# Will this change to a Trainium2 kernel pass its check?

The kernel runs 3 model parts in a row (cnx2, whispe, mpt1b) on the 8 cores of one Trainium2 chip. It is written with Tile and Bass and kept as a source tree under src/, which a build step joins into one file. The check builds it, runs it in the instruction-level simulator with the race detector on, and compares the outputs with a reference. The source before the change passes.

## The change

~~~diff
--- a/src/cnx2/plan.py
+++ b/src/cnx2/plan.py
@@ -3,7 +3,7 @@
 from concourse.expressions_rust import smax, smin
 from src.cnx2.config import C, F, G, HALO, HID, OWN, ROWS, T, TAPS
 from src.common import columns, rows
-from src.common.state import BF, F32, P, spread
+from src.common.state import BF, F32, P, spread, whole
 TAP_VECTORS = ("cnx2_taps0",)
 VECTORS = ("cnx2_g_a0", "cnx2_b_a0", "cnx2_b_up0", "cnx2_grn0")
 def plan(p):
@@ -36,21 +36,24 @@
     p.add("c_yt", [P, C], BF, "attn", "oproj")
 def front_loads(k):
     first = smin(smax(k.pid * OWN - HALO, 0), T - ROWS)
-    k.stream.load(k.t("c_x")[:], k.ins["cnx2_x"][bass.ds(first, ROWS), :])
     shift = np.array([[3.0]] + [[0.0]] * 6 + [[-3.0]], np.float32)
     table = k.nc.inline_tensor(shift, name="cnx2_shift")
-    k.stream.load(k.t("c_shift")[:], spread(table[bass.ds(k.pid, 1), :], [P, 1]))
+    return [
+        whole(k, "c_x", k.ins["cnx2_x"][bass.ds(first, ROWS), :]),
+        whole(k, "c_shift", spread(table[bass.ds(k.pid, 1), :], [P, 1])),
+    ]
 def up_loads(k):
-    k.stream.load(k.t("c_wup")[:], k.ins["cnx2_w_up0"][:, :].rearrange("(g p) f -> p g f", p=P))
+    return [whole(k, "c_wup", k.ins["cnx2_w_up0"][:, :].rearrange("(g p) f -> p g f", p=P))]
 def scale_loads(k):
-    k.stream.load(k.t("c_ls")[:], spread(k.ins["cnx2_ls0"][:].unsqueeze(0), [P, C]))
-    k.stream.load(k.t("c_lrow")[:], k.ins["cnx2_b_down0"][:].unsqueeze(0))
+    return [
+        whole(k, "c_ls", spread(k.ins["cnx2_ls0"][:].unsqueeze(0), [P, C])),
+        whole(k, "c_lrow", k.ins["cnx2_b_down0"][:].unsqueeze(0)),
+    ]
 def down_loads(k):
-    k.stream.load(k.t("c_wdn")[:], k.ins["cnx2_w_down0"][:, :].rearrange("(f p) c -> p f c", p=P))
+    return [whole(k, "c_wdn", k.ins["cnx2_w_down0"][:, :].rearrange("(f p) c -> p f c", p=P))]
 def residual_loads(k):
-    x = k.ins["cnx2_x"]
-    for at, i in enumerate((4, 5, 4, 5, 0, 1, 2, 3)):
-        k.stream.load(k.t("c_xr")[16 * at : 16 * at + 16, :], x[bass.ds(k.pid * 16 + 128 * i, 16), :])
+    x, r = k.ins["cnx2_x"], k.t("c_xr")
+    return [[(r, r[16 * at : 16 * at + 16, :], x[bass.ds(k.pid * 16 + 128 * i, 16), :]) for at, i in enumerate((4, 5, 4, 5, 0, 1, 2, 3))]]
 def views(k, names):
     v = [k.ins[n] for n in names]
     return [x[:].rearrange("(n p) -> n p", p=P) if len(x.shape) == 1 else x[:, :].rearrange("j (g p) -> (j g) p", p=P) for x in v]
--- a/src/cnx2/up.py
+++ b/src/cnx2/up.py
@@ -9,8 +9,7 @@
         tiles = [(2 * wave + a, n, k.bank(4 * wave + 2 * a + n, [P, N], F32, "up")) for a in range(2) for n in range(2)]
         for chunk in range(2):
             if wave == 0 and chunk == 1:
-                k.stream.after(last)
-                window()
+                window(last)
             for f, n, ps in tiles:
                 for i in range(4):
                     g = 4 * chunk + i
--- a/src/common/columns.py
+++ b/src/common/columns.py
@@ -3,11 +3,15 @@
     p.add(f"{name}_rows", [rows, P], BF, "start", "norm0")
     p.add(f"{name}_b", [P, rows], BF, "start", last)
     p.add(f"{name}_f", [P, rows], F32, "start", last)
+def copies(k, name, vectors):
+    rows, at, out = k.t(f"{name}_rows"), 0, []
+    for v in vectors:
+        out.append((rows, rows[at : at + v.shape[0], :], v))
+        at += v.shape[0]
+    return out
 def load(k, name, vectors, engine):
-    rows, at = k.t(f"{name}_rows"), 0
-    for v in vectors:
-        engine.dma_start(rows[at : at + v.shape[0], :], v)
-        at += v.shape[0]
+    for _, out, src in copies(k, name, vectors):
+        engine.dma_start(out, src)
 def turn(k, name, vectors, bank):
     rows = k.t(f"{name}_rows")
     total = sum(v.shape[0] for v in vectors)
--- a/src/common/consts.py
+++ b/src/common/consts.py
@@ -1,6 +1,6 @@
 import numpy as np
 from concourse import bass, mybir
-from src.common.state import BF, F32, P
+from src.common.state import BF, F32, P, whole
 EQ = mybir.AluOpType.is_equal
 def plan(p):
     p.add("ident", [P, P], BF, "start", "end")
@@ -43,12 +43,14 @@
         for j in range(8):
             b[r, 8 * r + j, j] = 1
     return q.reshape(P, 4, 64), h.reshape(P, 2, 8), b
-def load(k):
+def loads(k):
     q, h, b = pick_tables()
     both = np.concatenate([q.reshape(P, 256), h.reshape(P, 16)], axis=1)
-    k.stream.load(k.t("pick_f")[:], k.nc.inline_tensor(both, name="pick_table")[:, :])
     table = k.nc.inline_tensor(b, name="pick_b_table")
-    k.stream.load(k.t("pick_b")[:], table[bass.ds(k.pid, 1), :, :].rearrange("o b j -> (o b) j"))
+    return [
+        whole(k, "pick_f", k.nc.inline_tensor(both, name="pick_table")[:, :]),
+        whole(k, "pick_b", table[bass.ds(k.pid, 1), :, :].rearrange("o b j -> (o b) j")),
+    ]
 def cast(k):
     k.dve.tensor_copy(k.t("pick_q")[:].rearrange("p i n -> p (i n)"), k.t("pick_f")[:, :256])
     k.dve.tensor_copy(k.t("pick_h")[:].rearrange("p h j -> p (h j)"), k.t("pick_f")[:, 256:])
--- a/src/common/filler.py
+++ /dev/null
@@ -1,11 +0,0 @@
-class Filler:
-    def __init__(self):
-        self.steps = []
-    def add(self, *steps):
-        self.steps += steps
-    def take(self, n=1):
-        for _ in range(min(n, len(self.steps))):
-            self.steps.pop(0)()
-    def rest(self):
-        self.take(len(self.steps))
-
--- a/src/common/state.py
+++ b/src/common/state.py
@@ -15,6 +15,9 @@
         return self.arena.get(name)
     def bank(self, first, shape, dtype=F32, name="ps"):
         return self.arena.bank(first, shape, dtype, name)
+def whole(k, name, src):
+    t = k.t(name)
+    return [(t, t[:], src)]
 def spread(ap, shape):
     return ap.broadcast_to(list(shape))
 
--- a/src/common/stream.py
+++ b/src/common/stream.py
@@ -1,14 +1,21 @@
 from concourse import mybir
 SYNC = mybir.DependencyInfo(mybir.DependencyClass.Sync, mybir.DependencyReason.DATA)
+RING = 32
+PER_COPY = 16
 class Stream:
     def __init__(self, k):
-        self.k, self.gate = k, None
-    def after(self, instruction):
-        self.gate = instruction
-    def load(self, tile, src):
-        d = self.k.sp.dma_start(tile, src)
-        if self.gate is not None:
-            self.k.tc.add_manual_dep(d.ins, self.gate.ins.name, SYNC, reason="window of the stream")
-            self.gate = None
-        return d
+        self.k, self.turn = k, 0
+        self.ring = [k.tc.alloc_semaphore(f"stream_{i}") for i in range(RING)]
+    def window(self, name, entries, after=None):
+        done = {}
+        with self.k.tc.tile_critical(name=f"stream_{name}", done=done) as section:
+            if after is not None:
+                self.k.tc.add_manual_dep(section, after.ins.name, SYNC, reason="window of the stream")
+            for copies in entries:
+                sem = self.ring[self.turn % RING]
+                self.turn += 1
+                for _, out, src in copies:
+                    self.k.sp.dma_start(out, src).then_inc(sem, PER_COPY)
+                tiles = list({id(t): t for t, _, _ in copies}.values())
+                done[(sem, PER_COPY * len(copies))] = tiles
 
--- a/src/mpt1b/plan.py
+++ b/src/mpt1b/plan.py
@@ -1,18 +1,18 @@
 from src.common import columns
-from src.common.state import BF, F32, P
+from src.common.state import BF, F32, P, whole
 from src.mpt1b.config import B, CHUNKS, COLS, E, G, HPC, PAIRS, PAST, RUN
 VECTORS = ("mpt1b_g_a",)
 ROWS = 2 * G
 def plan(p):
-    p.add("m_wraw", [P, 2 * G, 3, COLS], BF, "attn", "norm3")
-    p.add("m_w", [P, G, 3, COLS], BF, "oproj", "qkv3")
-    p.add("m_wtmp", [P, 3, COLS], F32, "oproj", "norm3")
-    p.add("m_wo", [P, 2 * G, COLS], BF, "ffn", "oproj3")
+    p.add("m_wraw", [P, 2 * G, 3, COLS], BF, "down", "qkv")
+    p.add("m_w", [P, G, 3, COLS], BF, "turn", "qkv3")
+    p.add("m_wtmp", [P, 3, COLS], F32, "turn", "qkv")
+    p.add("m_wo", [P, 2 * G, COLS], BF, "oproj", "oproj3")
     turned = (("start", "norm0", "norm0"), ("start", "norm0", "norm0"), ("up", "grn", "grn"), ("up", "norm1", "turn"))
     for i, (loaded, begin, end) in enumerate(turned):
         p.add(f"m_k{i}", [P, CHUNKS // 4, RUN, E], BF, loaded, end)
         p.add(f"m_kT{i}", [E, PAIRS // 4, PAST], BF, begin, "scores")
-        p.add(f"m_v{i}", [P, PAIRS // 4, E], BF, "ffn", "mix")
+        p.add(f"m_v{i}", [P, PAIRS // 4, E], BF, "attn", "mix")
     p.add("m_slope", [PAIRS, 1], BF, "start", "norm0")
     p.add("m_nslope", [PAIRS, 1], F32, "start", "norm0")
     p.add("m_alibi", [PAIRS, PAST + 1], F32, "start", "scores")
@@ -32,17 +32,15 @@
     p.add("m_own", [B, COLS], BF, "oproj3", "end")
 def key_loads(k, quarters):
     past = k.ins["mpt1b_k_past"][:, :, :, :].flatten().rearrange("(q c p j e) -> q p c j e", q=4, p=P, j=RUN, e=E)
-    for i in quarters:
-        k.stream.load(k.t(f"m_k{i}")[:], past[i])
+    return [whole(k, f"m_k{i}", past[i]) for i in quarters]
 def weight_loads(k):
-    w = k.ins
-    for i, n in enumerate("qkv"):
-        k.stream.load(k.t("m_wraw")[:, :, i, :], w[f"mpt1b_w_{n}"][:, :].rearrange("(g p) f -> p g f", p=P))
-def value_loads(k):
-    for i in range(4):
-        k.stream.load(k.t(f"m_v{i}")[:], k.ins["mpt1b_v_past"][i * B // 4 : (i + 1) * B // 4, :, :, :].rearrange("b h s e -> s (b h) e"))
+    w = k.t("m_wraw")
+    return [[(w, w[:, :, i, :], k.ins[f"mpt1b_w_{n}"][:, :].rearrange("(g p) f -> p g f", p=P)) for i, n in enumerate("qkv")]]
+def value_loads(k, quarters):
+    past = k.ins["mpt1b_v_past"]
+    return [whole(k, f"m_v{i}", past[i * B // 4 : (i + 1) * B // 4, :, :, :].rearrange("b h s e -> s (b h) e")) for i in quarters]
 def project_loads(k):
-    k.stream.load(k.t("m_wo")[:], k.ins["mpt1b_w_o"][:, :].rearrange("(g p) f -> p g f", p=P))
+    return [whole(k, "m_wo", k.ins["mpt1b_w_o"][:, :].rearrange("(g p) f -> p g f", p=P))]
 def views(k):
     return [k.ins[v][:].rearrange("(n p) -> n p", p=P) for v in VECTORS]
 
--- a/src/schedule.py
+++ b/src/schedule.py
@@ -3,7 +3,6 @@
 from src.cnx2 import plan as cplan
 from src.common import columns, consts, deliver, exchange, gains, rows
 from src.common.arena import Arena, Plan
-from src.common.filler import Filler
 from src.common.state import Ctx
 from src.mpt1b import kcache, mix, scores
 from src.mpt1b import oproj as moproj
@@ -50,18 +49,14 @@
     taps_v, cv, wv = cplan.views(k, cplan.TAP_VECTORS), cplan.views(k, cplan.VECTORS), wplan.views(k) + mplan.views(k)
     columns.load(k, "ct", taps_v, k.act)
     k.pid = k.sp.partition_id()
-    cplan.front_loads(k)
+    k.stream.window("front", cplan.front_loads(k) + cplan.up_loads(k) + mplan.key_loads(k, (0, 1)))
     consts.make(k)
     conv.offsets(k)
     consts.warm(k, 8, 6)
     columns.load(k, "cv", cv, k.act)
     kcache.slopes(k, k.act)
-    cplan.up_loads(k)
-    columns.load(k, "wm", wv, k.sp)
-    mplan.key_loads(k, (0, 1))
-    consts.load(k)
-    cplan.residual_loads(k)
-    cplan.scale_loads(k)
+    small = consts.loads(k) + cplan.residual_loads(k) + cplan.scale_loads(k) + [columns.copies(k, "wm", wv)]
+    k.stream.window("small", small)
     (taps,), (taps_b,) = columns.turn(k, "ct", taps_v, 7)
     diagonals = conv.diagonals(k, taps, taps_b)
     next(diagonals)
@@ -86,10 +81,9 @@
 def first_layer(k, x, c_grn, keys):
     alternate(keys[:16])
     consts.warm(k, 4, 6)
-    def window():
-        cplan.down_loads(k)
-        mplan.key_loads(k, (2, 3))
-        wplan.attention_loads(k)
+    def window(after):
+        loads = cplan.down_loads(k) + mplan.key_loads(k, (2, 3)) + wplan.attention_loads(k)
+        k.stream.window("up", loads, after)
     up.up(k, pieces(k.t("rx_a"), 2, 96), window, lambda: finish.bias_rows(k))
     consts.table(k, EXP)
     y0 = finish.begin(k, slice(64, 128), (6, 7))
@@ -104,8 +98,7 @@
         for i in range(4):
             first = down.down(k, part, half, i, i, i)
             if half == i == 0:
-                k.stream.after(first)
-                wplan.project_loads(k)
+                k.stream.window("down", mplan.weight_loads(k), first)
         x.scatter_rows(recv[:, half, :, :].rearrange("p i c -> p (i c)"), part[:, half, :, :].rearrange("p i c -> p (i c)"))
     return y0
 def second_layer(k, x, y0, vectors, keys):
@@ -128,14 +121,24 @@
     gather_groups(k, x, h1T, k.t("w_h1"))
     for half, ps in enumerate(y0):
         k.act.copy(k.t("c_y0")[OWN, 512 * half : 512 * half + 512], ps)
-    alternate(keys[25:])
+    joins = mqkv.joins(k, m_g)
+    for i, step in enumerate(keys[25:]):
+        step("act")
+        if i < 4:
+            joins.pop(0)()
+    x.scatter_rows(recvt.rearrange("p h i c -> p (h i c)"), partt[:].rearrange("p h i c -> p (h i c)"))
     x.gather_rows(k.t("rx_y0")[:], k.t("c_y0")[64:80, :])
-    x.scatter_rows(recvt.rearrange("p h i c -> p (h i c)"), partt[:].rearrange("p h i c -> p (h i c)"))
     consts.warm(k, 8, 5)
-    qkv.qkv(k, h1T)
-    wplan.forward_loads(k)
-    mplan.weight_loads(k)
+    last = qkv.project(k, h1T)
+    joins.pop(0)()
+    joins.pop(0)()
+    k.stream.window("attn", wplan.project_loads(k) + wplan.forward_loads(k) + mplan.value_loads(k, (0, 1)), last)
+    qkv.finish(k)
     qkv.turn_v(k, 5)
+    yt = finish.begin(k, slice(0, 32), (2, 3))
+    for half in range(2):
+        finish.sums(k, yt, half, recvt[:, half, :, :])
+        k.act.copy(k.t("c_yt")[64:96, 512 * half : 512 * half + 512], yt[half])
     attn.attend(k)
     x.scatter(k.t("rx_mix")[:], k.t("w_mix")[:].rearrange("p s a t -> p s (a t)"))
     k.pool.tensor_copy(k.t("c_y0")[LOW, :], k.t("rx_y0")[LOW, :])
@@ -144,25 +147,19 @@
     x2 = oproj.begin(k, (0, 1))
     for step in gains.scale(k, k.t("w_wup"), g_m):
         step()
-    yt = finish.begin(k, slice(0, 32), (2, 3))
-    for half in range(2):
-        finish.sums(k, yt, half, recvt[:, half, :, :])
-        k.act.copy(k.t("c_yt")[64:96, 512 * half : 512 * half + 512], yt[half])
-    oproj.project(k, x2, k.t("rx_mix"))
-    fill = Filler()
-    fill.add(*mqkv.joins(k, m_g))
-    fill.take(2)
+    for step in joins:
+        step()
+    deliver.rows(k, x, "tx_0", k.t("c_y0"), 4, k.outs[0][:512, :])
+    deliver.rows(k, x, "tx_1", k.t("c_yt"), 2, k.outs[0][512:, :])
+    last = oproj.project(k, x2, k.t("rx_mix"))
+    k.stream.window("oproj", mplan.value_loads(k, (2, 3)) + mplan.project_loads(k), last)
     n = rows.normalize(k, "w_n2", x2, slice(0, 128), 1e-5)
     rows.turn(k, n, slice(0, 128), (4, 5), [(k.t("w_h2c"), LOW), (k.t("w_h2o"), OWN)])
-    gather_groups(k, x, pieces(k.t("rx_b"), 2, 64), k.t("w_h2o"))
     ffn.up_crit(k, (2, 3))
     oproj.keep(k, x2)
-    fill.take(1)
     ffn.down_crit(k, 6)
     x.scatter_tokens(k.t("rx_crit")[:], k.t("w_partc")[:])
-    deliver.rows(k, x, "tx_0", k.t("c_y0"), 4, k.outs[0][:512, :])
-    deliver.rows(k, x, "tx_1", k.t("c_yt"), 2, k.outs[0][512:, :])
-    fill.take(1)
+    gather_groups(k, x, pieces(k.t("rx_b"), 2, 64), k.t("w_h2o"))
     y1c = wfinish.begin(k, (0, 1), 0, 8, k.t("pick_b")[:])
     wfinish.crit_sums(k, y1c, k.t("rx_crit")[:])
     n = rows.normalize(k, "w_n3", y1c, slice(0, 8), 1e-5)
@@ -172,16 +169,11 @@
     k.dve.tensor_copy(k.t("w_y1c")[:, 512:1024], y1c[1])
     rows.turn(k, k.t("w_y1c")[:], slice(0, 8), (6, 7), [(n3T[:, 1, :, :], slice(0, 8))])
     x.gather(k.t("rx_n3")[:].rearrange("p r a t -> p r (a t)"), n3T[:].rearrange("p a g j -> p (a g j)"))
-    fill.rest()
 def last_part(k, x):
     h2T, part = pieces(k.t("rx_b"), 2, 64), k.t("w_part")
     recv = k.t("rx_c")[:].rearrange("p (h i c) -> p h i c", h=2, i=4)
     for f in range(4):
-        last = ffn.up(k, f, h2T, 2 + f % 2)
-        if f == 0:
-            k.stream.after(last)
-            mplan.value_loads(k)
-            mplan.project_loads(k)
+        ffn.up(k, f, h2T, 2 + f % 2)
     consts.table(k, EXP)
     n3 = k.t("rx_n3")
     mqkv.qkv(k, n3, 6)
--- a/src/whispe/attn.py
+++ b/src/whispe/attn.py
@@ -14,37 +14,37 @@
     m = k.t("w_m")
     k.dve.tensor_reduce(m[:, 0, i : i + 1], ps[:], AX, MAX, negate=True)
     k.act.activation(k.t("w_p")[:, t, h, :], ps[:], EXP, bias=m[:, 0, i : i + 1], accum_out=m[:, 1, i : i + 1])
-def divide(k, i):
-    t, h = STEPS[i]
-    p, m = k.t("w_p")[:, t, h, :], k.t("w_m")
-    k.dve.reciprocal(m[:, 2, i : i + 1], m[:, 1, i : i + 1])
-    k.dve.tensor_scalar(p, p, m[:, 2, i : i + 1], None, MUL)
 def turn(k, i):
     t, h = STEPS[i]
     ps = k.bank(5 + i % 2, [P, R, P], BF, "turn")
     for r in range(R):
         k.pe.transpose(ps[:, r, :], k.t("w_p")[:, t, h, r * P : (r + 1) * P], k.t("ident")[:])
     (k.dve.tensor_copy if i % 4 == 3 else k.act.copy)(k.t("w_pT")[:, t, h, :, :], ps[:])
-def mix(k, t):
-    v, pT, out = k.t("w_v"), k.t("w_pT"), k.t("w_mix")
-    ps = k.bank(7, [P, P], F32, "mix")
-    for h in range(HPC):
-        at = slice(h * E, h * E + E)
-        for r in range(R):
-            k.pe.matmul(ps[at, :], v[:, r, at], pT[:, t, h, r, :], start=r == 0, stop=r == R - 1)
-    k.dve.tensor_copy(out[:, :, 1, 16 * t : 16 * t + 16], ps[:].rearrange("p (s q) -> p s q", q=16))
+def mix(k, i, ps):
+    t, h = STEPS[i]
+    at, m = slice(h * E, h * E + E), k.t("w_m")
+    for r in range(R):
+        k.pe.matmul(ps[:, at], k.t("w_pT")[:, t, h, r, :], k.t("w_v")[:, r, at], start=r == 0, stop=r == R - 1)
+    k.dve.reciprocal(m[:, 2, i : i + 1], m[:, 1, i : i + 1])
+    k.dve.tensor_scalar(k.t("w_rows")[:, t, at], ps[:, at], m[:, 2, i : i + 1], None, MUL)
+def place(k, t):
+    out = k.t("w_mix")
+    ps = k.bank(3, [P, P], BF, "mixT")
+    k.pe.transpose(ps[:], k.t("w_rows")[:, t, :], k.t("ident")[:])
+    k.act.copy(out[:, :, 1, 16 * t : 16 * t + 16], ps[:].rearrange("p (s q) -> p s q", q=16))
     if t == 0:
-        k.dve.tensor_copy(k.t("w_mixc")[:], ps[:, 0:64])
-        k.pool.tensor_copy(out[:, :, 0, :], spread(k.t("w_mixc")[:].unsqueeze(1), [P, 8, 64]))
+        k.act.copy(out[:, :, 0, :], spread(ps[:, 0:64].unsqueeze(1), [P, 8, 64]))
 def attend(k):
     n = len(STEPS)
-    for i in range(n + 2):
+    for i in range(n + 5):
         if i < n:
             exponent(k, i, scores(k, i))
-        if 1 <= i <= n:
-            divide(k, i - 1)
-        if i >= 2:
+        if 2 <= i < n + 2:
             turn(k, i - 2)
-            if i % 2:
-                mix(k, (i - 2) // 2)
+        if 3 <= i < n + 3:
+            if (i - 3) % HPC == 0:
+                rows = k.bank((7, 2)[(i - 3) // HPC % 2], [P, P], F32, "mix")
+            mix(k, i - 3, rows)
+        if i >= 5 and (i - 5) % HPC == HPC - 1:
+            place(k, (i - 5) // HPC)
 
--- a/src/whispe/oproj.py
+++ b/src/whispe/oproj.py
@@ -12,7 +12,8 @@
     w = k.t("w_wo")
     for h, ps in enumerate(halves):
         for r in range(8):
-            k.pe.matmul(ps, mix[:, r, :], w[:, r, 512 * h : 512 * h + 512], start=False, stop=r == 7)
+            last = k.pe.matmul(ps, mix[:, r, :], w[:, r, 512 * h : 512 * h + 512], start=False, stop=r == 7)
+    return last
 def keep(k, halves):
     for h, ps in enumerate(halves):
         k.act.copy(k.t("w_x2")[:, 512 * h : 512 * h + 512], ps)
--- a/src/whispe/plan.py
+++ b/src/whispe/plan.py
@@ -1,17 +1,17 @@
 from src.common import columns, rows
-from src.common.state import BF, F32, P
+from src.common.state import BF, F32, P, whole
 from src.whispe.config import C, F, G, HID, HPC, OWN, R, T
 VECTORS = ("whispe_g_a", "whispe_b_a", "whispe_g_m", "whispe_b_m", "whispe_b_q", "whispe_b_k", "whispe_b_v", "whispe_b_up")
 ROWS = 4 * G + 3 + F
 def plan(p):
     p.add("w_wqkv", [P, G, 3, P], BF, "up", "qkv")
-    p.add("w_wo", [P, 8, C], BF, "down", "oproj")
+    p.add("w_wo", [P, 8, C], BF, "qkv", "oproj")
     p.add("w_wup", [P, G, HID], BF, "qkv", "ffn")
     p.add("w_wdn", [P, F, C], BF, "qkv", "mix")
     p.add("w_bqkv", [P, 3], F32, "start", "qkv")
     p.add("w_bup", [P, F], F32, "start", "ffn")
-    p.add("w_bo", [1, C], BF, "down", "oproj")
-    p.add("w_bd", [1, C], BF, "down", "end")
+    p.add("w_bo", [1, C], BF, "qkv", "oproj")
+    p.add("w_bd", [1, C], BF, "qkv", "end")
     rows.plan(p, "w_n1", "norm1", "norm1")
     p.add("w_h1", [P, G, OWN], BF, "norm1", "qkv")
     for n in "qkv":
@@ -20,8 +20,8 @@
     p.add("w_m", [P, 3, HPC * R], F32, "attn", "attn")
     p.add("w_p", [P, R, HPC, T], BF, "attn", "attn")
     p.add("w_pT", [P, R, HPC, R, P], BF, "attn", "attn")
+    p.add("w_rows", [P, R, P], BF, "attn", "attn")
     p.add("w_mix", [P, 8, 2, OWN], BF, "attn", "oproj")
-    p.add("w_mixc", [P, OWN], BF, "attn", "attn")
     p.add("w_x2", [P, C], F32, "oproj", "end")
     rows.plan(p, "w_n2", "norm2", "norm2")
     p.add("w_h2c", [P, G, OWN], BF, "norm2", "crit")
@@ -35,17 +35,19 @@
     p.add("w_part", [P, 2, 4, 512], BF, "scores", "end")
     p.add("w_y1", [P, C], BF, "end", "end")
 def attention_loads(k):
-    w = k.ins
-    for i, n in enumerate("qkv"):
-        k.stream.load(k.t("w_wqkv")[:, :, i, :], w[f"whispe_w_{n}"][:, :].rearrange("(g p) f -> p g f", p=P))
+    w = k.t("w_wqkv")
+    return [[(w, w[:, :, i, :], k.ins[f"whispe_w_{n}"][:, :].rearrange("(g p) f -> p g f", p=P)) for i, n in enumerate("qkv")]]
 def project_loads(k):
-    k.stream.load(k.t("w_wo")[:], k.ins["whispe_w_o"][:, :].rearrange("(r p) c -> p r c", p=P))
-    for t, n in (("w_bo", "whispe_b_o"), ("w_bd", "whispe_b_down")):
-        k.stream.load(k.t(t)[:], k.ins[n][:].unsqueeze(0))
+    return [
+        whole(k, "w_wo", k.ins["whispe_w_o"][:, :].rearrange("(r p) c -> p r c", p=P)),
+        whole(k, "w_bo", k.ins["whispe_b_o"][:].unsqueeze(0)),
+        whole(k, "w_bd", k.ins["whispe_b_down"][:].unsqueeze(0)),
+    ]
 def forward_loads(k):
-    w = k.ins
-    k.stream.load(k.t("w_wup")[:], w["whispe_w_up"][:, :].rearrange("(g p) f -> p g f", p=P))
-    k.stream.load(k.t("w_wdn")[:], w["whispe_w_down"][:, :].rearrange("(f p) c -> p f c", p=P))
+    return [
+        whole(k, "w_wup", k.ins["whispe_w_up"][:, :].rearrange("(g p) f -> p g f", p=P)),
+        whole(k, "w_wdn", k.ins["whispe_w_down"][:, :].rearrange("(f p) c -> p f c", p=P)),
+    ]
 def views(k):
     return [k.ins[v][:].rearrange("(n p) -> n p", p=P) for v in VECTORS]
 
--- a/src/whispe/qkv.py
+++ b/src/whispe/qkv.py
@@ -7,8 +7,8 @@
         for g in range(G):
             k.pe.matmul(ps[:, i : i + 1], w[:, g, i, :], narrow[:, g : g + 1], start=g == 0, stop=g == G - 1)
     k.dve.tensor_tensor(k.t("w_bqkv")[:], ps[:], own, ADD)
-def qkv(k, h1T):
-    ps = {n: k.bank(bank, [P, T], F32, n) for _, n, bank, _ in ORDER}
+def project(k, h1T):
+    ps = k.held = {n: k.bank(bank, [P, T], F32, n) for _, n, bank, _ in ORDER}
     for chunk in range(2):
         for at, n, _, _ in ORDER:
             for i in range(4):
@@ -16,9 +16,11 @@
                 rhs = h1T[:, chunk, :, i, :].rearrange("p r (i q) -> p i r q", q=16)
                 last = k.pe.matmul(ps[n][:], k.t("w_wqkv")[:, g, at, :], rhs, start=g == 0, stop=g == G - 1)
             if chunk == 1 and n == "k":
-                k.stream.after(last)
+                mark = last
+    return mark
+def finish(k):
     for at, n, _, scale in ORDER:
-        k.dve.tensor_scalar(k.t(f"w_{n}T")[:], ps[n][:], k.t("w_bqkv")[:, at : at + 1], scale, ADD, MUL)
+        k.dve.tensor_scalar(k.t(f"w_{n}T")[:], k.held[n][:], k.t("w_bqkv")[:, at : at + 1], scale, ADD, MUL)
 def turn_v(k, bank):
     ps = k.bank(bank, [P, R, P], BF, "v")
     for r in range(R):
~~~

## Review

The change moves the tiles' plan phases (m_wraw, m_wtmp, w_wo and others) and replaces Stream.load by Stream.window. This look, from the calls p.add and k.t in the diff, asks where the arena, the phases and the context are defined and who uses the stream.

~~~text
$ grep -rnE 'class |PHASES|"norm0",|stream|Stream|def (get|bank|add|open|close|begin|enter|step|joins)|arena' src
src/mpt1b/kcache.py:5:    def step(n, engine="act"):
src/mpt1b/plan.py:11:    turned = (("start", "norm0", "norm0"), ("start", "norm0", "norm0"), ("up", "grn", "grn"), ("up", "norm1", "turn"))
src/mpt1b/plan.py:36:        k.stream.load(k.t(f"m_k{i}")[:], past[i])
src/mpt1b/plan.py:40:        k.stream.load(k.t("m_wraw")[:, :, i, :], w[f"mpt1b_w_{n}"][:, :].rearrange("(g p) f -> p g f", p=P))
src/mpt1b/plan.py:43:        k.stream.load(k.t(f"m_v{i}")[:], k.ins["mpt1b_v_past"][i * B // 4 : (i + 1) * B // 4, :, :, :].rearrange("b h s e -> s (b h) e"))
src/mpt1b/plan.py:45:    k.stream.load(k.t("m_wo")[:], k.ins["mpt1b_w_o"][:, :].rearrange("(g p) f -> p g f", p=P))
src/mpt1b/qkv.py:4:def joins(k, gain):
src/mpt1b/qkv.py:6:    def step(g):
src/mpt1b/oproj.py:3:def begin(k, bank):
src/cnx2/down.py:4:    def step(f):
src/cnx2/plan.py:19:    p.add("c_h", [P, G, OWN], BF, "norm0", "up")
src/cnx2/plan.py:39:    k.stream.load(k.t("c_x")[:], k.ins["cnx2_x"][bass.ds(first, ROWS), :])
src/cnx2/plan.py:42:    k.stream.load(k.t("c_shift")[:], spread(table[bass.ds(k.pid, 1), :], [P, 1]))
src/cnx2/plan.py:44:    k.stream.load(k.t("c_wup")[:], k.ins["cnx2_w_up0"][:, :].rearrange("(g p) f -> p g f", p=P))
src/cnx2/plan.py:46:    k.stream.load(k.t("c_ls")[:], spread(k.ins["cnx2_ls0"][:].unsqueeze(0), [P, C]))
src/cnx2/plan.py:47:    k.stream.load(k.t("c_lrow")[:], k.ins["cnx2_b_down0"][:].unsqueeze(0))
src/cnx2/plan.py:49:    k.stream.load(k.t("c_wdn")[:], k.ins["cnx2_w_down0"][:, :].rearrange("(f p) c -> p f c", p=P))
src/cnx2/plan.py:53:        k.stream.load(k.t("c_xr")[16 * at : 16 * at + 16, :], x[bass.ds(k.pid * 16 + 128 * i, 16), :])
src/cnx2/up.py:12:                k.stream.after(last)
src/cnx2/finish.py:8:def begin(k, rows, banks):
src/schedule.py:5:from src.common.arena import Arena, Plan
src/schedule.py:33:    with tc.sbuf_pool(name="arena", bufs=1) as sbuf, tc.psum_pool(name="banks", bufs=1) as psum:
src/schedule.py:107:                k.stream.after(first)
src/schedule.py:182:            k.stream.after(last)
src/common/filler.py:1:class Filler:
src/common/filler.py:4:    def add(self, *steps):
src/common/arena.py:5:class Spec:
src/common/arena.py:15:class Plan:
src/common/arena.py:19:    def add(self, name, shape, dtype, first, last):
src/common/arena.py:47:class Arena:
src/common/arena.py:50:    def get(self, name):
src/common/arena.py:55:    def bank(self, first, shape, dtype=mybir.dt.float32, name="ps"):
src/common/stream.py:3:class Stream:
src/common/stream.py:11:            self.k.tc.add_manual_dep(d.ins, self.gate.ins.name, SYNC, reason="window of the stream")
src/common/state.py:2:from src.common.stream import Stream
src/common/state.py:9:class Ctx:
src/common/state.py:10:    def __init__(self, tc, ins, outs, arena):
src/common/state.py:11:        self.tc, self.nc, self.ins, self.outs, self.arena = tc, tc.nc, ins, outs, arena
src/common/state.py:12:        self.stream = Stream(self)
src/common/state.py:15:        return self.arena.get(name)
(56 lines in all)
~~~

The classes Plan at src/common/arena.py:15 and Arena at line 47 hold the tiles. This look, from that output, asks how a tile gets its place and when a tile is created.

~~~text
$ cat -n src/common/arena.py | sed -n '1,70p'
1	from concourse import mybir
2	SBUF_BYTES = 207 * 1024
3	BANK = 2048
4	SIZE = {mybir.dt.bfloat16: 2, mybir.dt.float32: 4}
5	class Spec:
6	    def __init__(self, name, shape, dtype, first, last):
7	        self.name, self.shape, self.dtype, self.first, self.last = name, list(shape), dtype, first, last
8	        n = SIZE[dtype]
9	        for d in shape[1:]:
10	            n *= d
11	        self.bytes = -(-n // 32) * 32
12	        self.offset = None
13	    def meets(self, other):
14	        return self.first <= other.last and other.first <= self.last
15	class Plan:
16	    def __init__(self, stages):
17	        self.order = {s: i for i, s in enumerate(stages)}
18	        self.specs = {}
19	    def add(self, name, shape, dtype, first, last):
20	        assert name not in self.specs, name
21	        self.specs[name] = Spec(name, shape, dtype, self.order[first], self.order[last])
22	    def _first_fit(self, order):
23	        done = []
24	        for s in order:
25	            at = 0
26	            for o in sorted((o for o in done if o.meets(s)), key=lambda o: o.offset):
27	                if at + s.bytes <= o.offset:
28	                    break
29	                at = max(at, o.offset + o.bytes)
30	            s.offset = at
31	            done.append(s)
32	        return max(s.offset + s.bytes for s in done)
33	    def place(self):
34	        specs = list(self.specs.values())
35	        keys = (
36	            lambda s: (-(s.last - s.first) * s.bytes, s.name),
37	            lambda s: (-s.bytes, s.first - s.last, s.name),
38	            lambda s: (s.first - s.last, -s.bytes, s.name),
39	            lambda s: (-(s.bytes // 4096), s.first - s.last, s.name),
40	            lambda s: (s.first, -s.last, -s.bytes, s.name),
41	            lambda s: (-s.last, s.first, -s.bytes, s.name),
42	        )
43	        best = min(range(len(keys)), key=lambda i: self._first_fit(sorted(specs, key=keys[i])))
44	        top = self._first_fit(sorted(specs, key=keys[best]))
45	        assert top <= SBUF_BYTES, f"the plan needs {top} bytes of each partition"
46	        return top
47	class Arena:
48	    def __init__(self, plan, sbuf, psum):
49	        self.plan, self.sbuf, self.psum, self.made = plan, sbuf, psum, {}
50	    def get(self, name):
51	        if name not in self.made:
52	            s = self.plan.specs[name]
53	            self.made[name] = self.sbuf.tile(s.shape, s.dtype, name=name, offset=s.offset)
54	        return self.made[name]
55	    def bank(self, first, shape, dtype=mybir.dt.float32, name="ps"):
56	        return self.psum.tile(list(shape), dtype, name=f"{name}_b{first}", offset=first * BANK)
~~~

Since src/schedule.py:33 opens both pools and holds the order of calls, this look asks where the phases stand relative to the loads and which call order the changed hunks meet.

~~~text
$ cat -n src/schedule.py | sed -n '14,93p'
14	from src.whispe import plan as wplan
15	STAGES = (
16	    "start conv norm0 up grn down tail norm1 turn qkv attn oproj norm2 crit norm3 ffn qkv3 scores softmax mix oproj3 end"
17	).split()
18	OWN, LOW = slice(64, 128), slice(0, 64)
19	EXP, GELU = mybir.ActivationFunctionType.Exp, mybir.ActivationFunctionType.Gelu_apprx_tanh
20	def plan_all():
21	    p = Plan(STAGES)
22	    consts.plan(p)
23	    exchange.plan(p)
24	    deliver.plan(p)
25	    cplan.plan(p)
26	    wplan.plan(p)
27	    mplan.plan(p)
28	    columns.plan(p, "wm", wplan.ROWS + mplan.ROWS, "crit")
29	    return p
30	def run(tc, ins, outs):
31	    plan = plan_all()
32	    print("SBUF bytes a partition:", plan.place())
33	    with tc.sbuf_pool(name="arena", bufs=1) as sbuf, tc.psum_pool(name="banks", bufs=1) as psum:
34	        k = Ctx(tc, ins, outs, Arena(plan, sbuf, psum))
35	        with exchange.Exchange(k) as x, tc.manual_schedule():
36	            c_grn, vectors = front(k, x)
37	            keys = kcache.turns(k, (4, 5))
38	            y0 = first_layer(k, x, c_grn, keys)
39	            second_layer(k, x, y0, vectors, keys)
40	            last_part(k, x)
41	def pieces(t, c, n):
42	    return t[:, : c * 32 * n].rearrange("p (c r g t) -> p c r g t", c=c, r=8, g=4)
43	def gather_groups(k, x, out, own):
44	    for c in range(2):
45	        x.gather(out[:, c, :, :, :].rearrange("p r g t -> p r (g t)"), own[:, 4 * c : 4 * c + 4, :].rearrange("p g t -> p (g t)"))
46	def alternate(steps):
47	    for i, step in enumerate(steps):
48	        step("dve" if i % 2 else "act")
49	def front(k, x):
50	    taps_v, cv, wv = cplan.views(k, cplan.TAP_VECTORS), cplan.views(k, cplan.VECTORS), wplan.views(k) + mplan.views(k)
51	    columns.load(k, "ct", taps_v, k.act)
52	    k.pid = k.sp.partition_id()
53	    cplan.front_loads(k)
54	    consts.make(k)
55	    conv.offsets(k)
56	    consts.warm(k, 8, 6)
57	    columns.load(k, "cv", cv, k.act)
58	    kcache.slopes(k, k.act)
59	    cplan.up_loads(k)
60	    columns.load(k, "wm", wv, k.sp)
61	    mplan.key_loads(k, (0, 1))
62	    consts.load(k)
63	    cplan.residual_loads(k)
64	    cplan.scale_loads(k)
65	    (taps,), (taps_b,) = columns.turn(k, "ct", taps_v, 7)
66	    diagonals = conv.diagonals(k, taps, taps_b)
67	    next(diagonals)
68	    conv.selection(k)
69	    conv.turn(k)
70	    next(diagonals, None)
71	    consts.make_rest(k)
72	    halves = conv.convolve(k)
73	    n = rows.normalize(k, "c_n", halves, slice(0, 96), 1e-6)
74	    rows.turn(k, n, slice(0, 96), (4, 5), [(k.t("c_h"), slice(0, 96))])
75	    gather_groups(k, x, pieces(k.t("rx_a"), 2, 96), k.t("c_h"))
76	    (c_ga, _, c_bup, c_grn), (_, c_ba, _, _) = columns.turn(k, "cv", cv, 7)
77	    gains.bias(k, k.t("c_bup")[:], k.t("c_wup"), c_ba, c_bup, 6)
78	    for step in gains.scale(k, k.t("c_wup"), c_ga):
79	        step()
80	    vectors = columns.turn(k, "wm", wv, 7)
81	    consts.cast(k)
82	    kcache.alibi(k)
83	    consts.table(k, GELU)
84	    k.pid_dve = k.dve.partition_id()
85	    return c_grn, vectors
86	def first_layer(k, x, c_grn, keys):
87	    alternate(keys[:16])
88	    consts.warm(k, 4, 6)
89	    def window():
90	        cplan.down_loads(k)
91	        mplan.key_loads(k, (2, 3))
92	        wplan.attention_loads(k)
93	    up.up(k, pieces(k.t("rx_a"), 2, 96), window, lambda: finish.bias_rows(k))
~~~

Arena.get creates each tile at the planned offset at first use, and front runs under tc.manual_schedule. This look, from tile_critical in the new stream.py, asks where the library handles done, the section and the semaphores it is given.

~~~text
$ grep -rnE 'tile_critical|manual_schedule|def alloc_semaphore|def add_manual_dep|critical.*done|done.*critical' lib/concourse
(library or docs, not printed)
~~~

All of front was shown but not the second layer, so this look asks where joins, oproj, the second gather and the rx tiles stand in the second layer before the change, from src/schedule.py lines 94 on.

~~~text
$ cat -n src/schedule.py | sed -n '94,173p'
94	    consts.table(k, EXP)
95	    y0 = finish.begin(k, slice(64, 128), (6, 7))
96	    def meanwhile():
97	        for step in keys[16:24]:
98	            step("act")
99	        for step in down.fold_scale(k):
100	            step()
101	    grn.scale(k, x, c_grn, meanwhile)
102	    part, recv = k.t("c_part"), k.t("rx_b")[:].rearrange("p (h i c) -> p h i c", h=2, i=4)
103	    for half in range(2):
104	        for i in range(4):
105	            first = down.down(k, part, half, i, i, i)
106	            if half == i == 0:
107	                k.stream.after(first)
108	                wplan.project_loads(k)
109	        x.scatter_rows(recv[:, half, :, :].rearrange("p i c -> p (i c)"), part[:, half, :, :].rearrange("p i c -> p (i c)"))
110	    return y0
111	def second_layer(k, x, y0, vectors, keys):
112	    wide, narrow = vectors
113	    g_a, _, g_m, _, b_q, b_k, b_v, b_up, m_g = wide
114	    b_a, b_m = narrow[1], narrow[3]
115	    partt, recvt = k.t("c_partt"), k.t("rx_c")[:, :2048].rearrange("p (h i c) -> p h i c", h=2, i=2)
116	    for half in range(2):
117	        for i in range(2):
118	            down.down(k, partt, half, i, 4 + i, 2 * half + i)
119	    qkv.bias(k, b_a, k.t("wm_f")[:, 32:35], 4)
120	    for step in gains.scale(k, k.t("w_wqkv")[:].rearrange("p g n e -> p g (n e)"), g_a):
121	        step()
122	    recv = k.t("rx_b")[:].rearrange("p (h i c) -> p h i c", h=2, i=4)
123	    for half in range(2):
124	        finish.sums(k, y0, half, recv[:, half, :, :])
125	    n = rows.normalize(k, "w_n1", y0, OWN, 1e-5, lambda: keys[24]("act"))
126	    rows.turn(k, n, OWN, (0, 1), [(k.t("w_h1"), LOW)])
127	    h1T = pieces(k.t("rx_a"), 2, 64)
128	    gather_groups(k, x, h1T, k.t("w_h1"))
129	    for half, ps in enumerate(y0):
130	        k.act.copy(k.t("c_y0")[OWN, 512 * half : 512 * half + 512], ps)
131	    alternate(keys[25:])
132	    x.gather_rows(k.t("rx_y0")[:], k.t("c_y0")[64:80, :])
133	    x.scatter_rows(recvt.rearrange("p h i c -> p (h i c)"), partt[:].rearrange("p h i c -> p (h i c)"))
134	    consts.warm(k, 8, 5)
135	    qkv.qkv(k, h1T)
136	    wplan.forward_loads(k)
137	    mplan.weight_loads(k)
138	    qkv.turn_v(k, 5)
139	    attn.attend(k)
140	    x.scatter(k.t("rx_mix")[:], k.t("w_mix")[:].rearrange("p s a t -> p s (a t)"))
141	    k.pool.tensor_copy(k.t("c_y0")[LOW, :], k.t("rx_y0")[LOW, :])
142	    consts.table(k, GELU)
143	    gains.bias(k, k.t("w_bup")[:], k.t("w_wup"), b_m, b_up, 7)
144	    x2 = oproj.begin(k, (0, 1))
145	    for step in gains.scale(k, k.t("w_wup"), g_m):
146	        step()
147	    yt = finish.begin(k, slice(0, 32), (2, 3))
148	    for half in range(2):
149	        finish.sums(k, yt, half, recvt[:, half, :, :])
150	        k.act.copy(k.t("c_yt")[64:96, 512 * half : 512 * half + 512], yt[half])
151	    oproj.project(k, x2, k.t("rx_mix"))
152	    fill = Filler()
153	    fill.add(*mqkv.joins(k, m_g))
154	    fill.take(2)
155	    n = rows.normalize(k, "w_n2", x2, slice(0, 128), 1e-5)
156	    rows.turn(k, n, slice(0, 128), (4, 5), [(k.t("w_h2c"), LOW), (k.t("w_h2o"), OWN)])
157	    gather_groups(k, x, pieces(k.t("rx_b"), 2, 64), k.t("w_h2o"))
158	    ffn.up_crit(k, (2, 3))
159	    oproj.keep(k, x2)
160	    fill.take(1)
161	    ffn.down_crit(k, 6)
162	    x.scatter_tokens(k.t("rx_crit")[:], k.t("w_partc")[:])
163	    deliver.rows(k, x, "tx_0", k.t("c_y0"), 4, k.outs[0][:512, :])
164	    deliver.rows(k, x, "tx_1", k.t("c_yt"), 2, k.outs[0][512:, :])
165	    fill.take(1)
166	    y1c = wfinish.begin(k, (0, 1), 0, 8, k.t("pick_b")[:])
167	    wfinish.crit_sums(k, y1c, k.t("rx_crit")[:])
168	    n = rows.normalize(k, "w_n3", y1c, slice(0, 8), 1e-5)
169	    n3T = k.t("w_n3T")
170	    rows.turn(k, n, slice(0, 8), (4, 5), [(n3T[:, 0, :, :], slice(0, 8))])
171	    k.act.copy(k.t("w_y1c")[:, 0:512], y1c[0])
172	    k.dve.tensor_copy(k.t("w_y1c")[:, 512:1024], y1c[1])
173	    rows.turn(k, k.t("w_y1c")[:], slice(0, 8), (6, 7), [(n3T[:, 1, :, :], slice(0, 8))])
~~~

Some of the joins are now popped one at a time, and src/mpt1b/qkv.py:4 defines them. This look asks how many steps joins returns, what each one reads and writes, and when its tiles are created.

~~~text
$ cat -n src/mpt1b/qkv.py | sed -n '1,45p'
1	from concourse import bass
2	from src.common.state import ADD, BF, F32, MUL, P
3	from src.mpt1b.config import B, E, G, HPC, SCALE
4	def joins(k, gain):
5	    raw, w, tmp = k.t("m_wraw"), k.t("m_w"), k.t("m_wtmp")
6	    def step(g):
7	        k.dve.tensor_scalar(tmp[:], raw[:, g, :, :], gain[:, g : g + 1], None, MUL)
8	        k.dve.scalar_tensor_tensor(w[:, g, :, :], raw[:, G + g, :, :], gain[:, G + g : G + g + 1], tmp[:], MUL, ADD)
9	    return [lambda *engine, g=g: step(g) for g in range(G)]
10	def qkv(k, n3, bank):
11	    ps = k.bank(bank, [E, 3 * HPC, B], F32, "qkv")
12	    for i in range(3):
13	        for hd in range(HPC):
14	            for g in range(G):
15	                k.pe.matmul(ps[:, i * HPC + hd, :], k.t("m_w")[:, g, i, hd * E : hd * E + E], n3[:, :, 0, 8 * g : 8 * g + 8], start=g == 0, stop=g == G - 1)
16	    q, kk, v = (ps[:, i * HPC : i * HPC + HPC, :] for i in range(3))
17	    k.act.mul(k.t("m_qT")[:], q, SCALE)
18	    k.dve.tensor_scalar(k.t("m_qs")[:], q, SCALE, None, MUL)
19	    k.dve.tensor_tensor(k.t("m_qk")[:].rearrange("p b h -> p h b"), k.t("m_qs")[:], kk, MUL)
20	    k.act.copy(k.t("m_vT")[:].rearrange("p b h -> p h b"), v)
21	def residual(k, n3):
22	    own = n3[:, :, 1, bass.ds(k.pid_dve % 4 * 16, 16)].rearrange("p r (g j) -> p r g j", j=8)
23	    k.dve.tensor_copy(k.t("m_y1")[:].rearrange("p g (r j) -> p r g j", j=8), own)
~~~

MPT1B joins gives G steps that read m_wraw and write m_w and m_wtmp; the diff ends m_wraw at stage qkv, yet two pops and a final loop follow. The grep pointed to tile_rust.pyi:849 and 667 in lib/concourse. What does tile_critical promise for done, entry waits and its body?

~~~text
$ cat -n lib/concourse/tile_rust.pyi | sed -n '845,924p'
(library or docs, not printed)
~~~

The planned stages and sizes decide whether bytes are shared. Which values do G, COLS, B, E, HPC and the remaining plan sizes take, and how many key steps exist?

~~~text
$ grep -rnE '^[A-Z_, ]+ = |p\.add\(|steps?\.append|return \[|rows\.plan|range\(' src/mpt1b
src/mpt1b/mix.py:7:    for m in range(PAIRS):
src/mpt1b/mix.py:11:    k.dve.tensor_tensor(new[:], share[:], k.t("m_vT")[:].rearrange("p b h -> p (b h)"), MUL)
src/mpt1b/mix.py:12:    k.dve.tensor_tensor(k.t("m_mix")[:].rearrange("p h b -> p b h"), ps[:].rearrange("p (b h) -> p b h", h=HPC), new[:].rearrange("p (b h) -> p b h", h=HPC), ADD)
src/mpt1b/kcache.py:9:        for j in range(RUN):
src/mpt1b/kcache.py:11:        out = kT[:, RUN * c : RUN * c + RUN, :].rearrange("p n (j i) -> p j n i", j=RUN)
src/mpt1b/kcache.py:12:        (k.act.copy if engine == "act" else k.dve.tensor_copy)(out, ps[:].rearrange("p j (n i) -> p j n i", n=RUN))
src/mpt1b/kcache.py:13:    return [lambda *engine, n=n: step(n, *engine) for n in range(CHUNKS)]
src/mpt1b/kcache.py:15:    for h in range(HPC):
src/mpt1b/kcache.py:20:    k.pool.iota(a[:, :PAST].rearrange("p (j i) -> p j i", j=RUN), pattern=[[-1, RUN], [-RUN, PAST // RUN]], base=PAST, channel_multiplier=0, allow_small_or_imprecise_dtypes=True)
src/mpt1b/config.py:1:B, C, HEADS, E, PAST = 64, 2048, 16, 128, 128
src/mpt1b/config.py:2:G = C // 256
src/mpt1b/config.py:3:HPC = HEADS // 8
src/mpt1b/config.py:4:PAIRS = B * HPC
src/mpt1b/config.py:5:COLS = C // 8
src/mpt1b/config.py:6:EPS = 1e-5
src/mpt1b/config.py:7:SCALE = 0.088388348
src/mpt1b/config.py:8:RUN = 4
src/mpt1b/config.py:9:CHUNKS = PAIRS // RUN
src/mpt1b/config.py:10:SHARDS = {
src/mpt1b/plan.py:4:VECTORS = ("mpt1b_g_a",)
src/mpt1b/plan.py:5:ROWS = 2 * G
src/mpt1b/plan.py:7:    p.add("m_wraw", [P, 2 * G, 3, COLS], BF, "attn", "norm3")
src/mpt1b/plan.py:8:    p.add("m_w", [P, G, 3, COLS], BF, "oproj", "qkv3")
src/mpt1b/plan.py:9:    p.add("m_wtmp", [P, 3, COLS], F32, "oproj", "norm3")
src/mpt1b/plan.py:10:    p.add("m_wo", [P, 2 * G, COLS], BF, "ffn", "oproj3")
src/mpt1b/plan.py:13:        p.add(f"m_k{i}", [P, CHUNKS // 4, RUN, E], BF, loaded, end)
src/mpt1b/plan.py:14:        p.add(f"m_kT{i}", [E, PAIRS // 4, PAST], BF, begin, "scores")
src/mpt1b/plan.py:15:        p.add(f"m_v{i}", [P, PAIRS // 4, E], BF, "ffn", "mix")
src/mpt1b/plan.py:16:    p.add("m_slope", [PAIRS, 1], BF, "start", "norm0")
src/mpt1b/plan.py:17:    p.add("m_nslope", [PAIRS, 1], F32, "start", "norm0")
src/mpt1b/plan.py:18:    p.add("m_alibi", [PAIRS, PAST + 1], F32, "start", "scores")
src/mpt1b/plan.py:19:    p.add("m_y1", [P, 2, B], BF, "qkv3", "oproj3")
src/mpt1b/plan.py:20:    p.add("m_qs", [E, HPC, B], F32, "qkv3", "scores")
src/mpt1b/plan.py:21:    p.add("m_qT", [E, HPC, B], BF, "qkv3", "scores")
src/mpt1b/plan.py:22:    p.add("m_qk", [E, B, HPC], F32, "qkv3", "scores")
src/mpt1b/plan.py:23:    p.add("m_vT", [E, B, HPC], F32, "qkv3", "mix")
src/mpt1b/plan.py:24:    p.add("m_sT", [P, PAIRS], F32, "scores", "scores")
src/mpt1b/plan.py:25:    p.add("m_s", [PAIRS, PAST + 1], F32, "scores", "softmax")
src/mpt1b/plan.py:26:    p.add("m_st", [PAIRS, 4], F32, "scores", "mix")
src/mpt1b/plan.py:27:    p.add("m_p", [PAIRS, PAST], BF, "scores", "mix")
(68 lines in all)
~~~

G is 8 and 32 key steps exist, so keys[25:] holds 7: four joins run there, two after project and two after attend, while m_wraw ends at qkv. tile_critical only showed its signature. How do the docs treat tiles at overlapping offsets, old tiles and done?

~~~text
$ grep -rnE 'offset=|overlap|done=|same bytes|add_manual_dep|older tile|released' docs
(library or docs, not printed)
~~~

The bytes of m_wraw and m_wtmp after qkv can go to tiles that begin at attn or oproj. From the whispe plan before the change, which sizes and stages do the attention and weight tiles have?

~~~text
$ grep -rnE 'p\.add\(|^[A-Z][A-Z_, ]* = |rows\.plan' src/whispe
src/whispe/config.py:1:T, C, H, HEADS, E = 512, 1024, 4096, 16, 64
src/whispe/config.py:2:G = C // 128
src/whispe/config.py:3:OWN = T // 8
src/whispe/config.py:4:HPC = HEADS // 8
src/whispe/config.py:5:HID = H // 8
src/whispe/config.py:6:F = HID // 128
src/whispe/config.py:7:R = T // 128
src/whispe/config.py:8:EPS = 1e-5
src/whispe/config.py:9:SCALE = 0.125
src/whispe/config.py:10:SHARDS = {
src/whispe/attn.py:4:EXP = mybir.ActivationFunctionType.Exp
src/whispe/attn.py:5:STEPS = [(t, h) for t in range(R) for h in range(HPC)]
src/whispe/plan.py:4:VECTORS = ("whispe_g_a", "whispe_b_a", "whispe_g_m", "whispe_b_m", "whispe_b_q", "whispe_b_k", "whispe_b_v", "whispe_b_up")
src/whispe/plan.py:5:ROWS = 4 * G + 3 + F
src/whispe/plan.py:7:    p.add("w_wqkv", [P, G, 3, P], BF, "up", "qkv")
src/whispe/plan.py:8:    p.add("w_wo", [P, 8, C], BF, "down", "oproj")
src/whispe/plan.py:9:    p.add("w_wup", [P, G, HID], BF, "qkv", "ffn")
src/whispe/plan.py:10:    p.add("w_wdn", [P, F, C], BF, "qkv", "mix")
src/whispe/plan.py:11:    p.add("w_bqkv", [P, 3], F32, "start", "qkv")
src/whispe/plan.py:12:    p.add("w_bup", [P, F], F32, "start", "ffn")
src/whispe/plan.py:13:    p.add("w_bo", [1, C], BF, "down", "oproj")
src/whispe/plan.py:14:    p.add("w_bd", [1, C], BF, "down", "end")
src/whispe/plan.py:15:    rows.plan(p, "w_n1", "norm1", "norm1")
src/whispe/plan.py:16:    p.add("w_h1", [P, G, OWN], BF, "norm1", "qkv")
src/whispe/plan.py:18:        p.add(f"w_{n}T", [P, T], BF, "qkv", "attn")
src/whispe/plan.py:19:    p.add("w_v", [P, R, P], BF, "qkv", "attn")
src/whispe/plan.py:20:    p.add("w_m", [P, 3, HPC * R], F32, "attn", "attn")
src/whispe/plan.py:21:    p.add("w_p", [P, R, HPC, T], BF, "attn", "attn")
src/whispe/plan.py:22:    p.add("w_pT", [P, R, HPC, R, P], BF, "attn", "attn")
src/whispe/plan.py:23:    p.add("w_mix", [P, 8, 2, OWN], BF, "attn", "oproj")
src/whispe/plan.py:24:    p.add("w_mixc", [P, OWN], BF, "attn", "attn")
src/whispe/plan.py:25:    p.add("w_x2", [P, C], F32, "oproj", "end")
src/whispe/plan.py:26:    rows.plan(p, "w_n2", "norm2", "norm2")
src/whispe/plan.py:27:    p.add("w_h2c", [P, G, OWN], BF, "norm2", "crit")
src/whispe/plan.py:28:    p.add("w_h2o", [P, G, OWN], BF, "norm2", "ffn")
src/whispe/plan.py:29:    p.add("w_hidc", [P, F, OWN], BF, "crit", "crit")
src/whispe/plan.py:30:    p.add("w_partc", [P, 512], BF, "crit", "norm3")
src/whispe/plan.py:31:    p.add("w_y1c", [8, C], BF, "norm3", "end")
src/whispe/plan.py:32:    rows.plan(p, "w_n3", "norm3", "norm3")
src/whispe/plan.py:33:    p.add("w_n3T", [P, 2, G, 8], BF, "norm3", "qkv3")
(45 lines in all)
~~~

The whole placement also needs the tiles of the exchange, the constants, the rows and the columns. From Plan.add in arena.py, which of those are live from qkv to oproj, and at what size?

~~~text
$ grep -rnE 'p\.add\(|^[A-Z][A-Z_, ]* = [0-9(]|def plan' src/common
src/common/arena.py:2:SBUF_BYTES = 207 * 1024
src/common/arena.py:3:BANK = 2048
src/common/rows.py:4:def plan(p, name, first, last):
src/common/rows.py:5:    p.add(f"{name}_st", [P, 16], F32, first, last)
src/common/rows.py:6:    p.add(f"{name}_n", [P, 1024], BF, first, last)
src/common/state.py:5:ADD, SUB, MUL, MAX, POW = (getattr(mybir.AluOpType, x) for x in ("add", "subtract", "mult", "max", "pow"))
src/common/state.py:7:CORES = 8
src/common/state.py:8:P = 128
src/common/consts.py:5:def plan(p):
src/common/consts.py:6:    p.add("ident", [P, P], BF, "start", "end")
src/common/consts.py:7:    p.add("ident_f", [P, P], F32, "start", "end")
src/common/consts.py:8:    p.add("ones_f", [P, P], F32, "start", "end")
src/common/consts.py:9:    p.add("ones_b", [1, P], BF, "start", "end")
src/common/consts.py:10:    p.add("idle", [P, 512], BF, "start", "end")
src/common/consts.py:11:    p.add("half", [P, 4], F32, "start", "grn")
src/common/consts.py:12:    p.add("minus_half", [P, 1], F32, "start", "end")
src/common/consts.py:13:    p.add("pick_f", [P, 272], F32, "start", "norm0")
src/common/consts.py:14:    p.add("pick_q", [P, 4, 64], BF, "start", "end")
src/common/consts.py:15:    p.add("spare", [P, 1], F32, "start", "end")
src/common/consts.py:16:    p.add("pick_h", [P, 2, 8], BF, "start", "end")
src/common/consts.py:17:    p.add("pick_b", [P, 8], F32, "start", "end")
src/common/columns.py:2:def plan(p, name, rows, last):
src/common/columns.py:3:    p.add(f"{name}_rows", [rows, P], BF, "start", "norm0")
src/common/columns.py:4:    p.add(f"{name}_b", [P, rows], BF, "start", last)
src/common/columns.py:5:    p.add(f"{name}_f", [P, rows], F32, "start", last)
src/common/exchange.py:4:COUNT = 24
src/common/exchange.py:5:def plan(p):
src/common/exchange.py:6:    p.add("rx_a", [P, 6144], BF, "start", "end")
src/common/exchange.py:7:    p.add("rx_b", [P, 4096], BF, "start", "end")
src/common/exchange.py:8:    p.add("rx_c", [P, 4096], BF, "start", "end")
src/common/exchange.py:9:    p.add("rx_grn", [P, 8], F32, "start", "end")
src/common/exchange.py:10:    p.add("rx_y0", [P, 1024], BF, "start", "end")
src/common/exchange.py:11:    p.add("rx_mix", [P, 8, P], BF, "start", "end")
src/common/exchange.py:12:    p.add("rx_crit", [P, 512], BF, "start", "end")
src/common/exchange.py:13:    p.add("rx_n3", [P, 8, 2, 64], BF, "start", "end")
src/common/exchange.py:14:    p.add("rx_mix3", [P, 8, P], BF, "start", "end")
src/common/exchange.py:15:    p.add("rx_y2", [64, 8, 256], BF, "start", "end")
src/common/exchange.py:16:BUFFERS = ("rx_a", "rx_b", "rx_c", "rx_grn", "rx_y0", "rx_mix", "rx_crit", "rx_n3", "rx_mix3", "rx_y2")
src/common/deliver.py:5:NODE_CORES = 128
src/common/deliver.py:6:def plan(p):
(43 lines in all)
~~~

The stage ranges printed let m_wraw (16*3*256*2 = 24576 bytes, ending at qkv) share bytes with tiles starting at attn, such as m_v0 and w_p. The docs grep pointed to 02-tile.md, lines 48 and 62. What happens if an older tile is read after a newer tile on its bytes is written?

~~~text
$ cat -n docs/trainium-docs/programming-models/02-tile.md | sed -n '26,85p'
(library or docs, not printed)
~~~

Section 02-tile.md answers the question: a first write waits for the last use of the older tile on its bytes. Two joins come after attend, while m_wraw and m_wtmp are planned only to qkv. Exact offsets, the drain rules of tile_critical, reused ring semaphores and c_y0's plan line were not seen. Does the build find a cycle of waits?

## Verdict

1. The diff plans m_wraw down..qkv and m_wtmp ..qkv; before, both ended at norm3.
2. G is 8, so qkv.py:9 returns 8 joins. Four run with the key steps, two after project and two after attend. The last two read m_wraw and write m_wtmp beyond their stages.
3. Spec.meets (arena.py:13-14) then lets tiles that begin at attn take those bytes. Printed sizes live at attn, without these two tiles: constants 3200, rx 42016, whispe weights 36896, attention 23648, m_w 12288, kT 32768, m_v 32768, alibi 544, wm 352, c_yt 2048, together 186528. Adding 24576 and 3072 gives 214176, above 211968 (line 45), so bytes are shared. The partner is likely m_v0, m_v1 or w_p; m_v2 and m_v3 would be harmless, being loaded after the joins.
4. Tile makes a new tile's first write wait for the old tile's last use. If w_p shares, attend waits for a DVE join that follows attend's own DVE work. If m_v0 or m_v1 shares, the attn section also loads w_wup, which gains.bias and gains.scale use before the joins; the section likely waits at its entry. Either closes a cycle.
5. Open: exact offsets, ring reuse after 32 entries, drains of a section, and memory at down (the cnx2 sizes). PSUM banks 2, 3 and 7 in attend come from the pool with tracked waits. The cycle weighs most.

Forecast: deadlock.

## The check

~~~text
tile_stack_cnx2_whispe_mpt1b.py: 33 modules, 1112 lines
E   concourse.bass_interp.DeadlockException: Deadlock detected!
E   Tile m_v0_967 (needed by I-2348, InstRemoteWaitInc from src/common/stream.py:11) is waiting for a slot of tag 'offset=0 bytes=8192 bufs=1 align_bytes=32' of pool 'arena' (bufs=1); live tiles on the bytes of that tag's free slots: m_wraw_708.
E   Tile w_p_1017 (needed by I-1018, InstActivation from src/whispe/attn.py:16) is waiting for a slot of tag 'offset=139264 bytes=8192 bufs=1 align_bytes=32' of pool 'arena' (bufs=1); live tiles on the bytes of that tag's free slots: m_wtmp_867.
E   If tiles on the same bytes must be live at the same time, give one of them other bytes, for example with offset= or a larger ring window.
Core 0 deadlocked waiting for tile slot m_v0_967 (space=SB, bytes=1048576, tag=Some("offset=0 bytes=8192 bufs=1 align_bytes=32_arena_95")) in I-2348
Core 0 deadlocked waiting for tile slot w_p_1017 (space=SB, bytes=1048576, tag=Some("offset=139264 bytes=8192 bufs=1 align_bytes=32_arena_95")) in I-1018
(cores stuck: [0]; every core's waits and its program are in check.log)
1 failed
~~~

## Finding the cause

The check answered: the build finds a cycle, with m_v0 waiting for m_wraw at offset 0 and w_p waiting for m_wtmp at offset 139264. Both live tiles are used by the two joins after attend. Does running those joins after qkv.project, within the planned stages, clear the build?

The build names m_v0 (offset 0) waiting for m_wraw, and w_p (offset 139264, attn.py:16) waiting for m_wtmp. src/mpt1b/plan.py now ends m_wraw and m_wtmp at qkv, so tiles that begin at attn lie on their bytes. mqkv.joins returns 8 steps (G is 8). Four run in the loop over keys[25:] and two after qkv.project. The last two run in second_layer after attn.attend, where they read m_wraw and write m_wtmp. The first write of w_p waits for those joins, and they follow attend's own DVE work, which needs w_p. The attn window waits for m_wraw while w_wup, loaded in the same window, is used before the joins. The loop left after attend, together with the shortened stages, set it off.

~~~diff
--- a/src/schedule.py
+++ b/src/schedule.py
@@ -130,8 +130,8 @@
     x.gather_rows(k.t("rx_y0")[:], k.t("c_y0")[64:80, :])
     consts.warm(k, 8, 5)
     last = qkv.project(k, h1T)
-    joins.pop(0)()
-    joins.pop(0)()
+    for step in joins:
+        step()
     k.stream.window("attn", wplan.project_loads(k) + wplan.forward_loads(k) + mplan.value_loads(k, (0, 1)), last)
     qkv.finish(k)
     qkv.turn_v(k, 5)
@@ -146,8 +146,6 @@
     gains.bias(k, k.t("w_bup")[:], k.t("w_wup"), b_m, b_up, 7)
     x2 = oproj.begin(k, (0, 1))
     for step in gains.scale(k, k.t("w_wup"), g_m):
-        step()
-    for step in joins:
         step()
     deliver.rows(k, x, "tx_0", k.t("c_y0"), 4, k.outs[0][:512, :])
     deliver.rows(k, x, "tx_1", k.t("c_yt"), 2, k.outs[0][512:, :])
~~~

The build should no longer stop on m_v0 and w_p, since the last use of m_wraw and m_wtmp then comes before the attn window and attend. The kernel likely passes; a further fault in sections or ring semaphores, which were not read, would show only now.

~~~text
tile_stack_cnx2_whispe_mpt1b.py: 33 modules, 1110 lines
Relative error of output 0 in the simulator: 2.845e-03
Relative error of output 1 in the simulator: 4.492e-03
Relative error of output 2 in the simulator: 5.539e-03
1 passed
~~~

The fix was run again with one part left out at a time (lines of the changed kernel):
- src/schedule.py:133: needed; without it: E   concourse.bass_interp.WorkerFailure: Worker process crashed during simulation: 1 (exit code 1), 2 (exit code 1), 3 (exit code 1), 4 (exit code 1), 5 (exit code 1), 6 (exit code 1), 7 (exit code 1)
- src/schedule.py:149: needed; without it: E   concourse.bass_interp.DeadlockException: Deadlock detected!

## Why

In src/mpt1b/plan.py the change ends m_wraw and m_wtmp at stage qkv, but second_layer in src/schedule.py still ran the last two of eight joins, which use both, after attn.attend. The build stopped in Tile's scheduler: m_v0 waited for bytes held by m_wraw, and w_p for bytes held by m_wtmp. The w_p wait closes a cycle, since those DVE joins stand behind attend's DVE work, which needs w_p. With the remaining joins right after qkv.project and the later loop removed, the check passed; with that loop left in, it deadlocked again. The runs do not isolate whether either pair alone would stop the build.

What failed was using m_wraw and m_wtmp in joins placed after the first writes of later-stage tiles on their bytes; what held was finishing the joins before such writes.

Read before the verdict: src/common/arena.py:1-70, src/schedule.py:14-93, src/schedule.py:94-173, src/mpt1b/qkv.py:1-45, lib/concourse/tile_rust.pyi:845-924, docs/trainium-docs/programming-models/02-tile.md:26-85.
